# Will this change to a Trainium2 kernel pass its check?

The kernel runs 3 model parts in a row (tinyllama, hgrn, minicpm2) on the 8 cores of one Trainium2 chip. It is written with Tile and Bass and kept as a source tree under src/, which a build step joins into one file. The check builds it, runs it in the instruction-level simulator with the race detector on, and compares the outputs with a reference. The source before the change passes.

## The change

~~~diff
--- a/src/hgrn/mlp.py
+++ b/src/hgrn/mlp.py
@@ -19,7 +19,7 @@
         yield
 def down(cx, part, ring):
     nc, hid, n = cx.nc, cx["hid2" + part.name], part.n
-    out = cx.tile("part2", [128, 8, 2, n], BF16)
+    out = cx.tile("part2", [128, 8, 2, n], BF16, part.name)
     nc.gpsimd.memset(out[:, OWNERS:], 0.0)
     for s in range(OWNERS):
         ps = cx.bank([128, 2, n], F32, ring)
@@ -49,7 +49,7 @@
     nc.vector.tensor_tensor(out=pre[:].rearrange("p s i t -> p (s i) t"), in0=ps[:].rearrange("p s i t -> p (s i) t"), in1=row, op=ALU.mult)
     nc.scalar.activation(out=side[:], in_=pre[:, 0], func=ACT.Silu)
     nc.vector.tensor_tensor(out=hid[:], in0=side[:], in1=pre[:, 1], op=ALU.mult)
-    out = cx.tile("part2", [128, 8, 2, n], BF16)
+    out = cx.tile("part2", [128, 8, 2, n], BF16, part.name)
     nc.gpsimd.memset(out[:, OWNERS:], 0.0)
     ps = cx.bank([128, OWNERS, 2, n], F32, (banks[1],))
     for s in range(OWNERS):
--- a/src/hgrn/plan.py
+++ b/src/hgrn/plan.py
@@ -7,10 +7,10 @@
     ("row3", 768, "gatesA", "gatesB", 2), ("gate_pre", 768, "gatesA", "gatesB", 2), ("gate_tanh", 768, "gatesA", "gatesB", 2),
     ("keep", 768, "gatesA", "gatesB", 4), ("leave", 768, "gatesA", "gatesB", 2), ("feed", 768, "gatesA", "gatesB", 4),
     ("lift2", 768, "gatesA", "gatesB", 2), ("side2", 384, "gatesA", "gatesB", 4), ("trail", 768, "gatesA", "gatesB", 4),
-    ("z", 384, "gatesA", "mix", 4), ("z_full", 3072, "upB", "proj2B"), ("z_half", 3456, "upB", "proj2B"),
-    ("xn2", 1536, "downB", "proj3", 2), ("xg2", 768, "downB", "mix", 2), ("xg2_allA", 6144, "upB", "proj3"), ("xg2_allB", 6144, "gatesB", "proj3"),
-    ("row4", 768, "mid", "proj3", 2), ("hid2", 1536, "mid", "proj3", 3),
-    ("part2", 6144, "up2", "up3", 2), ("recv2A", 6144, "gatesB", "proj3"), ("recv2T", 768, "gatesB", "proj3"), ("recv2D", 5376, "tail", "proj3"),
+    ("z", 384, "gatesA", "mix", 4), ("z_full", 3072, "upB", "tail"), ("z_half", 3456, "upB", "tail"), ("z_fullT", 384, "gatesB", "tail"), ("z_halfT", 448, "gatesB", "tail"),
+    ("xn2", 1536, "downB", "proj3", 3), ("xg2", 768, "downB", "mix", 3), ("xg2_allA", 6144, "upB", "proj3"), ("xg2_allT", 768, "gatesB", "proj3"), ("xg2_allD", 5376, "gatesB", "proj3"),
+    ("row4", 768, "mid", "proj3", 3), ("hid2", 1536, "mid", "proj3", 3),
+    ("part2A", 6144, "up2", "up3"), ("part2T", 768, "up2", "up3"), ("part2D", 5376, "up2", "up3"), ("recv2A", 6144, "gatesB", "proj3"), ("recv2T", 768, "gatesB", "proj3"), ("recv2D", 5376, "tail", "up3"),
     ("y1", 1536, "up2", "fin3"), ("x3", 100, "tail", "up3"), ("x3_all", 832, "gatesB", "qkv3"),
 ]
 def rows_192(name):
@@ -31,15 +31,14 @@
 def join_ends(cx):
     for t in cx.stream.arrived["wg2"]:
         cx.nc.scalar.copy(t[:, :, 192:256], t[:, :, 384:448])
-def _half(c):
-    every = [128, 8, 2 * c.n]
+def _part(c):
     return {
         "z": [("z_full", c.name, [128, 8, c.n], BF16), ("z_half", c.name, [128, 9, c.n], BF16)],
-        "xg2": [("xg2_all", c.name, every, BF16)],
+        "xg2": [("xg2_all", c.name, [128, 8, 2 * c.n], BF16)],
         "xg2 sums ": [("sums_all", "xg2" + c.name, [8, c.n], F32)],
-        "y1": [("dram", "y1" + c.name, [8, c.n // c.groups, c.groups * 256], BF16)],
+        "part2": [("recv2", c.name, [128, 8, 2 * c.n], BF16)],
     }
-EXCHANGES = {name + c.name: tiles for c in (A, B) for name, tiles in _half(c).items()}
-EXCHANGES |= {"part2" + c.name: [("recv2", c.name, [128, 8, 2 * c.n], BF16)] for c in (A, TAIL, BODY)}
+EXCHANGES = {name + c.name: tiles for c in (A, TAIL, BODY) for name, tiles in _part(c).items()}
+EXCHANGES |= {"y1" + c.name: [("dram", "y1" + c.name, [8, c.n // c.groups, c.groups * 256], BF16)] for c in (A, B)}
 EXCHANGES["x3"] = [("x3_all", "", [128, 8, 50], BF16)]
 
--- a/src/hgrn/project.py
+++ b/src/hgrn/project.py
@@ -1,10 +1,12 @@
 from src.common import matmul, residual
+from src.common.chunks import within
 from src.common.ctx import F32
 from src.tinyllama.project import send
-def run(cx, chunk, bank):
-    nc, y, n = cx.nc, cx["y0" + chunk.name], chunk.n
+def run(cx, chunk, whole, bank):
+    nc, n = cx.nc, chunk.n
+    y = cx["y0" + whole.name][:, :, within(chunk, whole)]
     ps = cx.bank([128, 2, n], F32, (bank,))
-    nc.tensor.matmul(ps[:], lhsT=cx["ident"][:], rhs=y[:], start=True, stop=False)
+    nc.tensor.matmul(ps[:], lhsT=cx["ident"][:], rhs=y, start=True, stop=False)
     for m in range(2):
         nc.tensor.matmul(ps[:, m], lhsT=cx["bias_o"][:, m * 128 : m * 128 + 128], rhs=cx["ones_row"][:, :n], start=False, stop=False)
     targets = [(ps[:, m], lambda k, m=m: cx.stream.ktile("wp2", k)[:, m * 128 : m * 128 + 128]) for m in range(2)]
--- a/src/hgrn/scan.py
+++ b/src/hgrn/scan.py
@@ -1,5 +1,6 @@
+from src.common.chunks import within
 from src.common.ctx import ALU, BF16, F32
-def run(cx, chunk):
+def run(cx, chunk, parts):
     nc, n, sent = cx.nc, chunk.n, []
     before = cx.live.get("trails", [None, None])
     trails = []
@@ -12,6 +13,8 @@
         sent.append(z)
         trails.append(trail)
     cx.live["trails"] = trails
-    cx.exchange.send_192("z" + chunk.name, cx["z_full" + chunk.name], cx["z_half" + chunk.name], sent[0][:], sent[1][:])
-    yield
+    for part in parts:
+        tokens, name = within(part, chunk), part.name
+        cx.exchange.send_192("z" + name, cx["z_full" + name], cx["z_half" + name], *(z[:, tokens] for z in sent))
+        yield
 
--- a/src/schedule.py
+++ b/src/schedule.py
@@ -15,8 +15,8 @@
     ("mixA", "mixB", "xg1A", "xg1B", "xg1 sums A", "xg1 sums B"),
     ("part1A", "y0gA", "y0g sums A"),
     ("zA", "part1B", "xg2A", "xg2 sums A", "y0gB", "y0g sums B"),
-    ("zB", "y0A", "xg2B", "xg2 sums B", "part2A", "y0B", "part2T", "x3"),
-    ("part2D", "m", "x4", "y1A", "y1B", "y2"),
+    ("zT", "xg2T", "xg2 sums T", "zD", "y0A", "part2T", "x3", "xg2D", "xg2 sums D", "part2A", "y0B"),
+    ("m", "x4", "part2D", "y1A", "y1B", "y2"),
 )
 ORDERED = {getattr(mybir.EngineType, e) for e in ("PE", "Activation", "DVE", "Pool", "SP")}
 ANY = tuple(range(7))
@@ -82,8 +82,8 @@
     go(up)
     cx.stream.feed("wgu2_rest")
     p2.join_ends(cx)
-    go(gates.run(cx, A, (0, 1, 2, 3, 4)), scan.run(cx, A))
-    down, projected = mlp1.down(cx, B, ANY), project2.run(cx, A, 6)
+    go(gates.run(cx, A, (0, 1, 2, 3, 4)), scan.run(cx, A, [A]))
+    down, projected = mlp1.down(cx, B, ANY), project2.run(cx, A, A, 6)
     go(down)
     turning = cache.turn(cx, lambda: cx.spare)
     cx.spare = (2, 3)
@@ -98,37 +98,38 @@
     gated = gates.run(cx, B, (0, 1, 2, 3, 4))
     cx.stream.hold(some(gated, 1))
     cx.stream.feed("wd2", "wq3")
-    go(gated, scan.run(cx, B))
+    go(gated)
+    sent = scan.run(cx, B, [TAIL, BODY])
+    some(sent, 1)
     qkv3.prepare(cx)
-    down, projected = mlp2.down(cx, A, ANY), project2.run(cx, B, 6)
-    some(up, 1)
     go(up)
-    some(down, 1)
+    projected, down = project2.run(cx, TAIL, B, 6), mlp2.down(cx, A, ANY)
+    some(projected, 1)
+    some(down, 2)
+    go(projected, sent)
+    some(down, 4)
     go(finish1.store(cx, A, 5))
-    some(down, 5)
-    some(projected, 1)
-    cx.spare = (2, 3)
-    some(turning, 4)
-    go(projected, down, finish1.store(cx, B, 5), turning)
-    tail = mlp2.few(cx, TAIL, B, mlp2.row(cx, B), (0, 1))
+    tail = mlp2.few(cx, TAIL, TAIL, mlp2.row(cx, TAIL), (0, 1))
     cx.stream.hold(some(tail, 1))
     cx.stream.feed("v_past", "wp3")
-    go(tail)
+    go(tail, turning, finish2.reduce(cx, TAIL, TAIL, 6))
+    projected = project2.run(cx, BODY, B, 5)
+    some(projected, 1)
+    go(projected, down, finish1.store(cx, B, 4))
 def minicpm2(cx):
-    body = (unit for stage in (mlp2.up(cx, BODY, B, (4, 5, 6)), mlp2.down(cx, BODY, (4, 5, 6))) for unit in stage)
-    go(finish2.reduce(cx, A, A, 6))
-    some(body, 1)
-    go(finish2.reduce(cx, TAIL, B, 6))
-    some(body, 1)
+    body = (unit for stage in (mlp2.up(cx, BODY, BODY, (4, 5, 6)), mlp2.down(cx, BODY, (4, 5, 6))) for unit in stage)
     asking = qkv3.run(cx)
     cx.stream.hold(some(asking, 1))
     cx.stream.feed("wgu3", "wd3")
+    go(mlp2.row(cx, BODY))
     some(body, 2)
     go(asking)
     scored = scores.run(cx)
     some(scored, 1)
-    go(body, scored, mix.run(cx))
-    go(project3.run(cx), finish2.store(cx, A, 4), finish2.reduce(cx, BODY, B, 5), finish2.store(cx, B, 0))
+    some(body, 2)
+    go(scored, mix.run(cx))
+    some(body, 6)
+    go(finish2.reduce(cx, A, A, 1), project3.run(cx), body, finish2.store(cx, A, 4))
     matmul.keep_warm(cx, 4096, 3)
-    go(mlp3.up(cx), mlp3.down(cx), finish3.run(cx))
+    go(mlp3.up(cx), finish2.reduce(cx, BODY, BODY, 1), finish2.store(cx, B, 2), mlp3.down(cx), finish3.run(cx))
 
~~~

## Review

The diff gives the tile part2 a per-part name in down and few of src/hgrn/mlp.py and in src/hgrn/plan.py splits some buffers into rows per part, lengthens some phase ranges and raises some copy counts. From the hunks of src/hgrn/mlp.py: which tiles do up, down, row and few allocate per part, and at which yields do they stop?

~~~text
$ cat -n src/hgrn/mlp.py | sed -n '1,70p'
1	from src.common import glu, matmul, norm
2	from src.common.chunks import within
3	from src.common.ctx import ACT, ALU, BF16, F32
4	from src.hgrn.config import D, KT, OWNERS
5	def row(cx, whole):
6	    return norm.gathered_row(cx, cx["sums_allxg2" + whole.name][:OWNERS], whole.groups, D, "row4", (7,), whole.name)
7	def up(cx, part, whole, ring, early=False):
8	    x = cx["xg2_all" + whole.name]
9	    tokens = within(part, whole)
10	    hid = cx.tile("hid2", [128, 4, part.n], BF16, part.name)
11	    ktiles = [(k, x[:, k // 2, (k % 2) * whole.n + tokens.start : (k % 2) * whole.n + tokens.stop]) for k in range(KT)]
12	    for i in range(4):
13	        ps = cx.bank([128, 2, part.n], F32, ring)
14	        for side, at in enumerate((i * 128, 512 + i * 128)):
15	            last = matmul.accumulate(cx, [(ps[:, side], lambda k, at=at: cx.stream.ktile("wgu2", k, "wgu2_rest")[:, at : at + 128])], ktiles)
16	        if early and i == 0:
17	            yield last
18	        glu.gated_pair(cx, ps[:], cx["row4" + whole.name][:, tokens], hid[:, i, :])
19	        yield
20	def down(cx, part, ring):
21	    nc, hid, n = cx.nc, cx["hid2" + part.name], part.n
22	    out = cx.tile("part2", [128, 8, 2, n], BF16)
23	    nc.gpsimd.memset(out[:, OWNERS:], 0.0)
24	    for s in range(OWNERS):
25	        ps = cx.bank([128, 2, n], F32, ring)
26	        for m in range(2):
27	            at = s * 256 + m * 128
28	            matmul.accumulate(cx, [(ps[:, m], lambda k, at=at: cx.stream.ktile("wd2", k)[:, at : at + 128])], [(k, hid[:, k, :]) for k in range(4)])
29	        (nc.scalar.copy if s % 2 else nc.vector.tensor_copy)(out[:, s], ps[:])
30	        yield
31	    _send(cx, part, out)
32	def _send(cx, part, out):
33	    recv = cx["recv2" + part.name]
34	    cx.exchange.send("part2" + part.name, [(recv[:], out[:].rearrange("p s m t -> p s (m t)"), "R p S f -> S p R f")], form="rearrange")
35	def few(cx, part, whole, scale, banks):
36	    nc, x, n, tokens = cx.nc, cx["xg2_all" + whole.name], part.n, within(part, whole)
37	    hid = cx.tile("hid2", [128, 4, n], BF16, part.name)
38	    ktiles = [(k, x[:, k // 2, (k % 2) * whole.n + tokens.start : (k % 2) * whole.n + tokens.stop]) for k in range(KT)]
39	    ps = cx.bank([128, 2, 4, n], F32, (banks[0],))
40	    for side in range(2):
41	        for i in range(4):
42	            at = side * 512 + i * 128
43	            last = matmul.accumulate(cx, [(ps[:, side, i], lambda k: cx.stream.ktile("wgu2", k, "wgu2_rest")[:, at : at + 128])], ktiles)
44	    yield last
45	    for _ in scale:
46	        pass
47	    row = cx["row4" + whole.name][:, tokens].unsqueeze(1).to_broadcast([128, 8, n])
48	    pre, side = cx.tile("pre", [128, 2, 4, n], F32), cx.tile("side", [128, 4, n], BF16)
49	    nc.vector.tensor_tensor(out=pre[:].rearrange("p s i t -> p (s i) t"), in0=ps[:].rearrange("p s i t -> p (s i) t"), in1=row, op=ALU.mult)
50	    nc.scalar.activation(out=side[:], in_=pre[:, 0], func=ACT.Silu)
51	    nc.vector.tensor_tensor(out=hid[:], in0=side[:], in1=pre[:, 1], op=ALU.mult)
52	    out = cx.tile("part2", [128, 8, 2, n], BF16)
53	    nc.gpsimd.memset(out[:, OWNERS:], 0.0)
54	    ps = cx.bank([128, OWNERS, 2, n], F32, (banks[1],))
55	    for s in range(OWNERS):
56	        for m in range(2):
57	            at = s * 256 + m * 128
58	            matmul.accumulate(cx, [(ps[:, s, m], lambda k: cx.stream.ktile("wd2", k)[:, at : at + 128])], [(k, hid[:, k, :]) for k in range(4)])
59	    nc.vector.tensor_copy(out[:, :OWNERS], ps[:])
60	    _send(cx, part, out)
61	    yield
~~~

In src/hgrn/mlp.py hid2 is allocated in up (line 10) and few (37), part2 in down (22) and few (52), and row4 by row (line 6). down yields after each of the OWNERS slices, with the send past its last yield; few sends before its last yield. Following the diff into src/hgrn/plan.py: which byte sizes, phases and copy counts do these names hold, and who shares their phases?

~~~text
$ cat -n src/hgrn/plan.py | sed -n '1,50p'
1	from src.common.chunks import A, B, BODY, TAIL
2	from src.common.ctx import BF16, F32
3	from src.common.stream import Load, by_ktiles
4	from src.hgrn.config import KT
5	BUFFERS = [
6	    ("half_bias", 8, "in", "gatesB"), ("bias_o", 512, "in", "proj2B"), ("ones_row", 384, "in", "proj2B"),
7	    ("row3", 768, "gatesA", "gatesB", 2), ("gate_pre", 768, "gatesA", "gatesB", 2), ("gate_tanh", 768, "gatesA", "gatesB", 2),
8	    ("keep", 768, "gatesA", "gatesB", 4), ("leave", 768, "gatesA", "gatesB", 2), ("feed", 768, "gatesA", "gatesB", 4),
9	    ("lift2", 768, "gatesA", "gatesB", 2), ("side2", 384, "gatesA", "gatesB", 4), ("trail", 768, "gatesA", "gatesB", 4),
10	    ("z", 384, "gatesA", "mix", 4), ("z_full", 3072, "upB", "proj2B"), ("z_half", 3456, "upB", "proj2B"),
11	    ("xn2", 1536, "downB", "proj3", 2), ("xg2", 768, "downB", "mix", 2), ("xg2_allA", 6144, "upB", "proj3"), ("xg2_allB", 6144, "gatesB", "proj3"),
12	    ("row4", 768, "mid", "proj3", 2), ("hid2", 1536, "mid", "proj3", 3),
13	    ("part2", 6144, "up2", "up3", 2), ("recv2A", 6144, "gatesB", "proj3"), ("recv2T", 768, "gatesB", "proj3"), ("recv2D", 5376, "tail", "proj3"),
14	    ("y1", 1536, "up2", "fin3"), ("x3", 100, "tail", "up3"), ("x3_all", 832, "gatesB", "qkv3"),
15	]
16	def rows_192(name):
17	    def fill(ins, t):
18	        src = ins[name]
19	        whole = src.rearrange("(c r) n -> r c n", r=192)
20	        pairs = src.rearrange("(j h r) n -> h r j n", h=2, r=192)
21	        return [(t[:, 0:8], whole[0:128]), (t[0:64, 8:12], pairs[0, 128:192]), (t[64:128, 8:12], pairs[1, 128:192])]
22	    return [([128, KT, 256], fill)]
23	_gate_up = by_ktiles(KT, 1024, 1, lambda ins: [(0, ins["hgrn_w_mgate"]), (512, ins["hgrn_w_mup"])])
24	LOADS = [
25	    Load("wg2", "upA", "gatesB", by_ktiles(KT, 640, 2, lambda ins: [(0, ins["hgrn_w_f"]), (256, ins["hgrn_w_u"]), (448, ins["hgrn_w_y"])])),
26	    Load("wp2", "upA", "proj2B", rows_192("hgrn_w_o_own")),
27	    Load("wgu2", "upA", "proj3", _gate_up[:3]),
28	    Load("wgu2_rest", "gatesA", "proj3", _gate_up[3:]),
29	    Load("wd2", "gatesB", "proj3", by_ktiles(4, 1536, 1, lambda ins: [(0, ins["hgrn_w_mdown"])])),
30	]
31	def join_ends(cx):
32	    for t in cx.stream.arrived["wg2"]:
33	        cx.nc.scalar.copy(t[:, :, 192:256], t[:, :, 384:448])
34	def _half(c):
35	    every = [128, 8, 2 * c.n]
36	    return {
37	        "z": [("z_full", c.name, [128, 8, c.n], BF16), ("z_half", c.name, [128, 9, c.n], BF16)],
38	        "xg2": [("xg2_all", c.name, every, BF16)],
39	        "xg2 sums ": [("sums_all", "xg2" + c.name, [8, c.n], F32)],
40	        "y1": [("dram", "y1" + c.name, [8, c.n // c.groups, c.groups * 256], BF16)],
41	    }
42	EXCHANGES = {name + c.name: tiles for c in (A, B) for name, tiles in _half(c).items()}
43	EXCHANGES |= {"part2" + c.name: [("recv2", c.name, [128, 8, 2 * c.n], BF16)] for c in (A, TAIL, BODY)}
44	EXCHANGES["x3"] = [("x3_all", "", [128, 8, 50], BF16)]
~~~

The src/hgrn/mlp.py lines show tiles made through cx.tile, cx.bank and indexed through cx[...], with a name argument for the part at lines 10 and 37. The question for src/common/ctx.py, the module that line 3 of src/hgrn/mlp.py imports: how does cx.tile turn a name and a part name into memory, and how are banks and live names kept?

~~~text
$ cat -n src/common/ctx.py | sed -n '1,75p'
1	from concourse import mybir
2	BF16, F32, I32 = mybir.dt.bfloat16, mybir.dt.float32, mybir.dt.int32
3	ALU, ACT = mybir.AluOpType, mybir.ActivationFunctionType
4	BANK = 2048
5	class Ctx:
6	    def __init__(self, tc, ins, outs, sbuf, psum, places):
7	        self.tc, self.nc, self.ins, self.outs = tc, tc.nc, ins, outs
8	        self.sbuf, self.psum, self.places = sbuf, psum, places
9	        self.live, self.turns = {}, {}
10	        self.pid = self.nc.sync.partition_id()
11	    def tile(self, name, shape, dtype, chunk=""):
12	        place = name + chunk if name + chunk in self.places else name
13	        offset, step, slots = self.places[place]
14	        turn = self.turns.get(place, 0)
15	        self.turns[place] = turn + 1
16	        size = 2 if dtype == BF16 else 4
17	        for n in shape[1:]:
18	            size *= n
19	        assert size <= step, f"{name}: {size} bytes in a buffer of {step}"
20	        t = self.sbuf.tile(list(shape), dtype, offset=offset + (turn % slots) * step, name=f"{name}{turn}")
21	        self.live[name + chunk] = t
22	        return t
23	    def __getitem__(self, name):
24	        return self.live[name]
25	    def bank(self, shape, dtype, ring):
26	        turn = self.turns.get(ring, 0)
27	        self.turns[ring] = turn + 1
28	        return self.psum.tile(list(shape), dtype, offset=ring[turn % len(ring)] * BANK, name=f"bank{ring[turn % len(ring)]}")
~~~

Line 12 of src/common/ctx.py prefers a place named after tile plus part, and line 20 takes slots in rotation; src/hgrn/plan.py sets phase ranges but those lines do not show how overlaps are ordered. EXCHANGES in the diff now names z, xg2 and part2 per part: which file allocates the receive tiles from EXCHANGES, and which sends use it?

~~~text
$ grep -rnE 'EXCHANGES|\.exchange|class Exchange|semaphore|GROUPS|\.places|BUFFERS' src
src/minicpm2/mix.py:39:    cx.exchange.send_192("m", cx["m_full"], cx["m_half"], mA[:], mB[:])
src/minicpm2/project.py:21:    cx.exchange.send_words("x4", cx["x4_all"], x4)
src/minicpm2/plan.py:5:BUFFERS = [
src/minicpm2/plan.py:36:EXCHANGES = {
src/minicpm2/finish.py:7:    cx.exchange.send_to_rank0("y2", recv[:], lambda r: [recv[rows, r] for rows in groups], [cx["part3"][rows] for rows in groups])
src/schedule.py:5:from src.common.exchange import Exchange
src/schedule.py:12:BUFFERS = consts.BUFFERS + p1.BUFFERS + p2.BUFFERS + p3.BUFFERS + [b for load in LOADS for b in load.buffers()]
src/schedule.py:13:EXCHANGES = p1.EXCHANGES | p2.EXCHANGES | p3.EXCHANGES
src/schedule.py:14:GROUPS = (
src/schedule.py:24:    places = arena.solve(BUFFERS)
src/schedule.py:35:            cx.exchange.finish()
src/schedule.py:47:    cx.exchange = Exchange(cx, [[(name, EXCHANGES[name]) for name in group] for group in GROUPS])
src/common/ctx.py:8:        self.sbuf, self.psum, self.places = sbuf, psum, places
src/common/ctx.py:12:        place = name + chunk if name + chunk in self.places else name
src/common/ctx.py:13:        offset, step, slots = self.places[place]
src/common/stream.py:20:        self.ring = [cx.tc.alloc_semaphore(f"weights{i}") for i in range(RING)]
src/common/stream.py:29:        cx, semaphore = self.cx, self.ring[self.turn % RING]
src/common/stream.py:35:        with cx.tc.tile_critical(name="load", done={(semaphore, 16 * len(parts)): [tile]}):
src/common/stream.py:38:                cx.nc.sync.dma_start(out=dst, in_=src).then_inc(semaphore, 16)
src/common/consts.py:4:BUFFERS = [
src/common/exchange.py:4:GROUPS = [list(range(8))]
src/common/exchange.py:10:class Exchange:
src/common/exchange.py:23:        self.opening = cx.tc.collective(replica_groups=GROUPS, shared_outs=landing, sems=slots, stream=f"group{self.at % 2}")
src/common/residual.py:4:from src.common.exchange import DRAM, ROWS
src/common/residual.py:17:    cx.exchange.send(name + chunk.name, [(every[:], sent[:].rearrange("p m t -> p (m t)"), ROWS)])
src/common/residual.py:25:    cx.exchange.send(f"{name} sums {chunk.name}", [(cx["sums_all" + name + chunk.name][:], sums[:], "R p f -> S (R p) f")])
src/common/residual.py:36:    cx.exchange.send_to_rank0(name + chunk.name, every[:, :, :], lambda r: [every[r]], [own[:].rearrange("p g c -> p (g c)")])
src/tinyllama/mlp.py:56:    cx.exchange.send("part1" + chunk.name, [(recv[:], part[:].rearrange("p s m t -> p s (m t)"), "R p S f -> S p R f")], form="rearrange")
src/tinyllama/plan.py:5:BUFFERS = [
src/tinyllama/plan.py:52:EXCHANGES = {name + c.name: tiles for c in (A, B) for name, tiles in _half(c).items()}
src/tinyllama/attention.py:3:from src.common.exchange import ROWS
src/tinyllama/attention.py:59:    cx.exchange.send("mix" + chunk.name, [(cx["mix_all" + chunk.name][:], mixT[:].rearrange("p m t -> p (m t)"), ROWS)])
src/hgrn/mlp.py:34:    cx.exchange.send("part2" + part.name, [(recv[:], out[:].rearrange("p s m t -> p s (m t)"), "R p S f -> S p R f")], form="rearrange")
src/hgrn/plan.py:5:BUFFERS = [
src/hgrn/plan.py:42:EXCHANGES = {name + c.name: tiles for c in (A, B) for name, tiles in _half(c).items()}
src/hgrn/plan.py:43:EXCHANGES |= {"part2" + c.name: [("recv2", c.name, [128, 8, 2 * c.n], BF16)] for c in (A, TAIL, BODY)}
src/hgrn/plan.py:44:EXCHANGES["x3"] = [("x3_all", "", [128, 8, 50], BF16)]
src/hgrn/finish.py:19:    cx.exchange.send_words("x3", cx["x3_all"], x3)
src/hgrn/scan.py:15:    cx.exchange.send_192("z" + chunk.name, cx["z_full" + chunk.name], cx["z_half" + chunk.name], sent[0][:], sent[1][:])
~~~

The diff hunks of src/schedule.py regroup the exchange names and move the units of the hgrn layer. The question for the top of src/schedule.py: what are the groups near line 15, and in which order do the stages run before hgrn in the old source?

~~~text
$ cat -n src/schedule.py | sed -n '1,80p'
1	from concourse import bass, mybir
2	from src.common import arena, consts, matmul, vectors
3	from src.common.chunks import A, B, BODY, TAIL
4	from src.common.ctx import BF16, F32, Ctx
5	from src.common.exchange import Exchange
6	from src.common.stream import Stream
7	from src.common.weave import run as go, some
8	from src.tinyllama import plan as p1, inputs, qkv as qkv1, attention, project as project1, mlp as mlp1, finish as finish1
9	from src.hgrn import plan as p2, gates, scan, project as project2, mlp as mlp2, finish as finish2
10	from src.minicpm2 import plan as p3, cache, qkv as qkv3, scores, mix, project as project3, mlp as mlp3, finish as finish3
11	LOADS = p1.LOADS + p2.LOADS + p3.LOADS
12	BUFFERS = consts.BUFFERS + p1.BUFFERS + p2.BUFFERS + p3.BUFFERS + [b for load in LOADS for b in load.buffers()]
13	EXCHANGES = p1.EXCHANGES | p2.EXCHANGES | p3.EXCHANGES
14	GROUPS = (
15	    ("mixA", "mixB", "xg1A", "xg1B", "xg1 sums A", "xg1 sums B"),
16	    ("part1A", "y0gA", "y0g sums A"),
17	    ("zA", "part1B", "xg2A", "xg2 sums A", "y0gB", "y0g sums B"),
18	    ("zB", "y0A", "xg2B", "xg2 sums B", "part2A", "y0B", "part2T", "x3"),
19	    ("part2D", "m", "x4", "y1A", "y1B", "y2"),
20	)
21	ORDERED = {getattr(mybir.EngineType, e) for e in ("PE", "Activation", "DVE", "Pool", "SP")}
22	ANY = tuple(range(7))
23	def run(tc, ins, outs):
24	    places = arena.solve(BUFFERS)
25	    with tc.tile_pool(name="arena", bufs=1) as sbuf, tc.psum_pool(name="banks", bufs=1) as psum:
26	        cx = Ctx(tc, dict(ins), outs, sbuf, psum, places)
27	        owned = bass.ds((cx.pid % 6) * 256, 256)
28	        for name in ("hgrn_w_o", "minicpm2_w_o"):
29	            cx.ins[name + "_own"] = cx.ins[name][:, owned]
30	        cx.stream = Stream(cx, LOADS)
31	        with tc.manual_schedule(engines=ORDERED):
32	            start(cx)
33	            hgrn(cx, tinyllama(cx))
34	            minicpm2(cx)
35	            cx.exchange.finish()
36	def start(cx):
37	    consts.warm(cx)
38	    consts.identity(cx, "ident", BF16)
39	    consts.identity(cx, "ident32", F32)
40	    inputs.load_angles(cx)
41	    inputs.load(cx)
42	    cx.stream.feed("wo1")
43	    cx.stream.feed("wgu1", count=10)
44	    inputs.load_own(cx)
45	    vectors.load(cx)
46	    cx.stream.feed("wgu1")
47	    cx.exchange = Exchange(cx, [[(name, EXCHANGES[name]) for name in group] for group in GROUPS])
48	def tinyllama(cx):
49	    qkv1.run(cx)
50	    consts.build(cx)
51	    attention.run(cx, {1: lambda: attention.send(cx, A), 2: lambda: attention.send(cx, B)})
52	    vectors.turn(cx)
53	    gates.prepare(cx)
54	    p1.join_ends(cx)
55	    first, second = project1.run(cx, A, 0), project1.run(cx, B, 1)
56	    some(first, 1)
57	    some(second, 1)
58	    go(first, second)
59	    up, scale = mlp1.up_by_rows(cx, A), mlp1.row(cx, A)
60	    cx.stream.hold(some(up, 1))
61	    cx.stream.feed("wd1", "wg2", "wp2", "wgu2", "k_past")
62	    some(up, 6)
63	    some(scale, 1)
64	    some(up, 3)
65	    go(scale)
66	    some(up, 4)
67	    scale, down = mlp1.row(cx, B), mlp1.down(cx, A, ANY)
68	    some(scale, 1)
69	    go(up)
70	    up = mlp1.up(cx, B, early=True)
71	    some(up, 1)
72	    go(scale)
73	    some(up, 2)
74	    go(down)
75	    return up
76	def hgrn(cx, up):
77	    summed = finish1.reduce(cx, A, 6)
78	    some(up, 2)
79	    some(summed, 1)
80	    some(up, 1)
~~~

The grep showed one Exchange in src/common/exchange.py:10, built at src/schedule.py:47 from the groups at lines 14 to 20, with a collective opened at line 23 that takes landing tiles and slots. Open hazards: send order inside a group, counts on shared semaphores, early landing into reused memory. Which semaphore does each send use, and what opens the next group?

~~~text
$ cat -n src/common/exchange.py | sed -n '1,80p'
1	from concourse import mybir
2	from concourse.replica_groups import get_cc_xor_peer_info
3	from src.common.ctx import F32
4	GROUPS = [list(range(8))]
5	ARMS = 256
6	FROM_ALL = "recv3"
7	DRAM = "dram"
8	SLOTS = 64
9	ROWS = "R p f -> S p R f"
10	class Exchange:
11	    def __init__(self, cx, groups):
12	        self.cx, self.groups, self.at, self.todo, self.unread = cx, groups, -1, [], {}
13	        self._open_next()
14	    def _open_next(self):
15	        self.at += 1
16	        if self.at == len(self.groups):
17	            return
18	        cx, group = self.cx, self.groups[self.at]
19	        self.todo = [name for name, _ in group]
20	        self._settle()
21	        landing = [self._landing(*tile) for _, tiles in group for tile in tiles]
22	        slots = SLOTS if self.at == 0 else 2 * len(landing)
23	        self.opening = cx.tc.collective(replica_groups=GROUPS, shared_outs=landing, sems=slots, stream=f"group{self.at % 2}")
24	        self.cc = self.opening.__enter__()
25	        self.free = list(self.cc.sems)
26	    def _landing(self, buffer, chunk, shape, dtype):
27	        cx = self.cx
28	        if buffer != DRAM:
29	            tile = cx.tile(buffer, shape, dtype, chunk)
30	            if buffer == FROM_ALL:
31	                cx.nc.gpsimd.memset(tile[:], 0.0)
32	            return tile[:]
33	        cx.live[DRAM + chunk] = cx.nc.dram_tensor(f"landing_{chunk}", list(shape), dtype)
34	        return cx[DRAM + chunk][:, :, :]
35	    def _sent(self, name):
36	        assert self.todo.pop(0) == name, name
37	        if not self.todo:
38	            self.opening.__exit__(None, None, None)
39	            self._open_next()
40	    def _settle(self, loose=2):
41	        for key in list(self.unread)[: max(len(self.unread) - loose, 0)]:
42	            cc, slot, count, sources = self.unread.pop(key)
43	            cc.wait_inc(slot, count, acquire_for_writing=sources, block_collective=True)
44	    def finish(self):
45	        self._settle(0)
46	    def send(self, name, parts, form="repeat"):
47	        assert self.todo[0] == name, (self.todo, name)
48	        self._settle(3)
49	        cc, arrived, read = self.cc, self.free.pop(), self.free.pop()
50	        total = 0
51	        for dst, src, pattern in parts:
52	            total += cc.remote_dma_broadcast_einops(dst, src, remote_sem=arrived, local_sem=read, **{form: pattern})
53	        cc.wait_inc(arrived, total, acquire=[dst for dst, _, _ in parts])
54	        count = len(parts) * self.cx.nc.gpsimd.remote_dma_broadcast_local_sem_inc
55	        self.unread[name] = (cc, read, count, [src for _, src, _ in parts])
56	        self._sent(name)
57	    def send_192(self, name, full, half, sent_full, sent_half):
58	        self.send(name, [(full, sent_full, ROWS), (half[0:64, 1:9], sent_half, ROWS), (half[64:128, 0:8], sent_half, ROWS)])
59	    def send_words(self, name, dst, src):
60	        self.send(name, [(dst[:].bitcast(F32), src[:].bitcast(F32), ROWS)])
61	    def send_to_rank0(self, name, dst, slot, src):
62	        assert self.todo[0] == name, (self.todo, name)
63	        cx, cc, arrived = self.cx, self.cc, self.free.pop()
64	        for arm in cx.tc.SwitchCoreId([mybir.EngineType.Pool], n=ARMS):
65	            rank = arm.logical % 8
66	            peer = _route(arm, rank, 0)
67	            for to, what in zip(slot(rank), src):
68	                cc.remote_dma(to, what, remote_sem=arrived, pid=peer.peer_pid, routing_id=peer.peer_routing_id, dma_engine_mask=peer.peer_dma_mask)
69	            if rank == 0:
70	                engines = len(src) * sum(bin(_route(arm, r, 0).peer_dma_mask).count("1") for r in range(8))
71	                cc.wait_inc(arrived, engines, acquire=[dst])
72	        self._sent(name)
73	def _route(arm, sender, receiver):
74	    return get_cc_xor_peer_info(arm.logical - arm.logical % 8 + sender, sender ^ receiver, node_id_4=arm.node_id_4)
~~~

In src/common/exchange.py one pool of slots serves each group, line 36 demands the listed send order, and lines 48 and 41 settle old sends. Hazards open: send order, and a bank of ring ANY (src/schedule.py:22) that the early down of A may take while the TAIL projection holds bank 6. Which units and rings follow in lines 76 to 135 of src/schedule.py?

~~~text
$ cat -n src/schedule.py | sed -n '76,136p'
76	def hgrn(cx, up):
77	    summed = finish1.reduce(cx, A, 6)
78	    some(up, 2)
79	    some(summed, 1)
80	    some(up, 1)
81	    go(summed)
82	    go(up)
83	    cx.stream.feed("wgu2_rest")
84	    p2.join_ends(cx)
85	    go(gates.run(cx, A, (0, 1, 2, 3, 4)), scan.run(cx, A))
86	    down, projected = mlp1.down(cx, B, ANY), project2.run(cx, A, 6)
87	    go(down)
88	    turning = cache.turn(cx, lambda: cx.spare)
89	    cx.spare = (2, 3)
90	    some(turning, 6)
91	    go(projected)
92	    summed, up, scale = finish1.reduce(cx, B, 6), mlp2.up(cx, A, A, (0, 1, 4, 5), early=True), mlp2.row(cx, A)
93	    some(summed, 1)
94	    some(scale, 1)
95	    some(up, 1)
96	    go(summed, scale)
97	    some(up, 1)
98	    gated = gates.run(cx, B, (0, 1, 2, 3, 4))
99	    cx.stream.hold(some(gated, 1))
100	    cx.stream.feed("wd2", "wq3")
101	    go(gated, scan.run(cx, B))
102	    qkv3.prepare(cx)
103	    down, projected = mlp2.down(cx, A, ANY), project2.run(cx, B, 6)
104	    some(up, 1)
105	    go(up)
106	    some(down, 1)
107	    go(finish1.store(cx, A, 5))
108	    some(down, 5)
109	    some(projected, 1)
110	    cx.spare = (2, 3)
111	    some(turning, 4)
112	    go(projected, down, finish1.store(cx, B, 5), turning)
113	    tail = mlp2.few(cx, TAIL, B, mlp2.row(cx, B), (0, 1))
114	    cx.stream.hold(some(tail, 1))
115	    cx.stream.feed("v_past", "wp3")
116	    go(tail)
117	def minicpm2(cx):
118	    body = (unit for stage in (mlp2.up(cx, BODY, B, (4, 5, 6)), mlp2.down(cx, BODY, (4, 5, 6))) for unit in stage)
119	    go(finish2.reduce(cx, A, A, 6))
120	    some(body, 1)
121	    go(finish2.reduce(cx, TAIL, B, 6))
122	    some(body, 1)
123	    asking = qkv3.run(cx)
124	    cx.stream.hold(some(asking, 1))
125	    cx.stream.feed("wgu3", "wd3")
126	    some(body, 2)
127	    go(asking)
128	    scored = scores.run(cx)
129	    some(scored, 1)
130	    go(body, scored, mix.run(cx))
131	    go(project3.run(cx), finish2.store(cx, A, 4), finish2.reduce(cx, BODY, B, 5), finish2.store(cx, B, 0))
132	    matmul.keep_warm(cx, 4096, 3)
133	    go(mlp3.up(cx), mlp3.down(cx), finish3.run(cx))
~~~

Lines 113 to 116 of src/schedule.py put few after the whole B projection; the diff puts the BODY projection after few, the feed of v_past and wp3 and the x3 send. bias_o, ones_row and wp2 end at proj2B in src/hgrn/plan.py while z_full moves to tail: which buffers begin at tail or just after proj2B, and how is the phase order listed?

~~~text
$ grep -rnE '"(tail|proj2B|up2|gatesB|qkv3|mid)"|offset|PHASES|slots' src
src/minicpm2/plan.py:6:    ("kT3", PAIRS * 642 * 2, "mid", "scores"),
src/minicpm2/plan.py:7:    ("h3", KT * 24 * 2, "qkv3", "qkv3"), ("flat3", 1280, "qkv3", "qkv3"), ("angles3", 128, "up2", "qkv3"),
src/minicpm2/plan.py:8:    ("rot3", 1024, "qkv3", "qkv3", 3), ("turned3", 512, "qkv3", "qkv3"), ("new_v", 128, "up2", "mix"),
src/minicpm2/plan.py:9:    ("qz", 1880, "up2", "scores"), ("own3", 48, "up2", "mix"), ("spread3", 48, "mix", "mix"),
src/minicpm2/plan.py:10:    ("p3", 1284, "scores", "mix"), ("pT3", 720, "mix", "mix"), ("p_new", 144, "up2", "mix"),
src/minicpm2/plan.py:12:    ("m_full", 384, "tail", "proj3"), ("m_half", 448, "tail", "proj3"),
src/minicpm2/plan.py:13:    ("xn3", 192, "proj3", "proj3"), ("sq3", 96, "proj3", "proj3"), ("x4", 100, "proj3", "fin3"), ("x4_all", 832, "tail", "fin3"),
src/minicpm2/plan.py:15:    ("part3", 768, "up3", "fin3"), ("y2", 768, "fin3", "fin3"), ("recv3", 6144, "tail", "fin3"),
src/minicpm2/plan.py:29:    Load("k_past", "upA", "proj2B", _past("minicpm2_k_past")),
src/minicpm2/plan.py:30:    Load("wq3", "gatesB", "qkv3", by_ktiles(KT, 320, 4, lambda ins: [(at, ins["minicpm2_w_" + x]) for at, x in ((0, "q"), (192, "k"), (256, "v"))])),
src/minicpm2/plan.py:31:    Load("v_past", "tail", "mix", _past("minicpm2_v_past")),
src/minicpm2/plan.py:32:    Load("wp3", "tail", "proj3", rows_192("minicpm2_w_o_own")),
src/minicpm2/plan.py:33:    Load("wgu3", "qkv3", "up3", by_ktiles(KT, 960, 1, lambda ins: [(0, ins["minicpm2_w_gate"]), (480, ins["minicpm2_w_up"])])),
src/minicpm2/plan.py:34:    Load("wd3", "qkv3", "up3", [([120, 4, 1536], _down)]),
src/common/transpose.py:3:    for offset, src in blocks:
src/common/transpose.py:6:        cx.nc.tensor.transpose(ps[at : at + m, offset : offset + k], src, cx["ident"][p : p + k, p : p + k])
src/common/ctx.py:13:        offset, step, slots = self.places[place]
src/common/ctx.py:20:        t = self.sbuf.tile(list(shape), dtype, offset=offset + (turn % slots) * step, name=f"{name}{turn}")
src/common/ctx.py:28:        return self.psum.tile(list(shape), dtype, offset=ring[turn % len(ring)] * BANK, name=f"bank{ring[turn % len(ring)]}")
src/common/arena.py:8:    for name, size, first, last, *slots in buffers:
src/common/arena.py:9:        step, slots = -(-size // ALIGN) * ALIGN, slots[0] if slots else 1
src/common/arena.py:10:        rows.append((step * slots, name, STAGE[first], STAGE[last], step, slots))
src/common/arena.py:23:    for total, name, first, last, step, slots in rows:
src/common/arena.py:30:        places[name] = (at, step, slots)
src/common/consts.py:20:    ("sq", 768, "proj", "tail", 2),
src/common/consts.py:21:    ("y_own", 1024, "up2", LAST, 2),
src/common/exchange.py:22:        slots = SLOTS if self.at == 0 else 2 * len(landing)
src/common/exchange.py:23:        self.opening = cx.tc.collective(replica_groups=GROUPS, shared_outs=landing, sems=slots, stream=f"group{self.at % 2}")
src/common/timeline.py:7:    "mid",
src/common/timeline.py:8:    "gatesB",
src/common/timeline.py:9:    "up2",
src/common/timeline.py:10:    "proj2B",
src/common/timeline.py:11:    "tail",
src/common/timeline.py:12:    "qkv3", "scores", "mix", "proj3",
src/tinyllama/plan.py:13:    ("xn1", 1536, "proj", "mid", 2), ("xg1", 768, "proj", "upB", 2), ("xg1_allA", 6144, "in", "upA"), ("xg1_allB", 6144, "in", "upB"),
src/tinyllama/plan.py:15:    ("part1", 6144, "upA", "gatesB"), ("recv1A", 6144, "proj", "upB"), ("recv1B", 6144, "upB", "mid"),
src/tinyllama/plan.py:16:    ("y0", 768, "upB", "up3", 2), ("y0g", 768, "upB", "tail", 2), ("y0g_allA", 6144, "upA", "gatesA"), ("y0g_allB", 6144, "upB", "gatesB"),
src/build.py:89:            self.edits.append((n.lineno, n.col_offset, n.end_col_offset, new))
src/build.py:95:                self.edit(n.lineno, n.col_offset, n.id, new)
src/build.py:103:                        self.edits.append((a.lineno, a.col_offset, a.end_col_offset, f"{a.name} as {self.prefix}{short}"))
(55 lines in all)
~~~

That grep gave the order up2, proj2B, tail in src/common/timeline.py and v_past and wp3 starting at tail, with k_past ending at proj2B. Open: v_past or wp3 over wp2, bias_o, ones_row or k_past, which the BODY projection and turning use after the feed; and part2A over a later buffer. How does src/common/arena.py sort and place the rows?

~~~text
$ grep -rnE . src/common/arena.py
1:import random
2:from src.common.timeline import STAGE
3:LIMIT = 207 * 1024
4:ALIGN = 32
5:TRIES = 4000
6:def solve(buffers):
7:    rows = []
8:    for name, size, first, last, *slots in buffers:
9:        step, slots = -(-size // ALIGN) * ALIGN, slots[0] if slots else 1
10:        rows.append((step * slots, name, STAGE[first], STAGE[last], step, slots))
11:    assert len({r[1] for r in rows}) == len(rows), "two buffers share a name"
12:    tops = []
13:    for seed in range(TRIES):
14:        shuffle = random.Random(seed)
15:        weight = {r[1]: r[0] * (r[3] - r[2] + 2) * shuffle.uniform(0.4, 1.0) for r in rows}
16:        places, top = _place(sorted(rows, key=lambda r: (-weight[r[1]], r[1])))
17:        if top <= LIMIT:
18:            return places
19:        tops.append(top)
20:    raise AssertionError(f"no room: {min(tops)}; needed by stage {_needed(rows)}")
21:def _place(rows):
22:    placed, places = [], {}
23:    for total, name, first, last, step, slots in rows:
24:        at = 0
25:        for low, high in sorted((o, o + t) for o, t, f, l in placed if f <= last and first <= l):
26:            if at + total <= low:
27:                break
28:            at = max(at, high)
29:        placed.append((at, total, first, last))
30:        places[name] = (at, step, slots)
31:    return places, max(o + t for o, t, _, _ in placed)
32:def _needed(rows):
33:    return {stage: sum(r[0] for r in rows if r[2] <= n <= r[3]) for stage, n in STAGE.items()}
~~~

Lines 13 to 18 of src/common/arena.py try random orders until everything fits, and line 25 keeps apart just buffers whose stages meet, so wp2, bias_o, ones_row and k_past may be overlaid by v_past or wp3; the lines do not give offsets. What do docs/ say on a tile made at an offset over an older tile that is read again later?

~~~text
$ grep -rnE 'offset=|overlap|released|after (its|the) release|stale|deadlock' docs
(library or docs, not printed)
~~~

The docs listing pointed to a section on offsets in docs/trainium-docs/programming-models/02-tile.md without giving its rule, so what an overlaid wp2 or k_past does stays open. The diff also passes TAIL and BODY as the whole to finish2.reduce while finish2.store keeps B and plan.py keeps one y1 slot. Which tiles does src/hgrn/finish.py read, write and send for part and whole?

~~~text
$ cat -n src/hgrn/finish.py | sed -n '1,40p'
1	from src.common import norm, residual
2	from src.common.chunks import TAIL, within
3	from src.common.ctx import ACT, BF16, F32
4	from src.hgrn.config import OWNERS
5	def reduce(cx, part, whole, bank):
6	    y = cx.live.get("y1") or cx.tile("y1", [128, 2, 384], BF16)
7	    old = cx["xn2" + whole.name][:, :, within(part, whole)]
8	    residual.reduce_received(cx, cx["recv2" + part.name], old, y[:, :, part.lo : part.lo + part.n], (bank,))
9	    if part is TAIL:
10	        _send_tail(cx, y[:, :, part.lo : part.lo + part.n])
11	    yield
12	def _send_tail(cx, y):
13	    nc = cx.nc
14	    x3, sq = cx.tile("x3", [128, 50], BF16), cx.tile("sq", [128, 2, 24], BF16)
15	    nc.gpsimd.memset(x3[:, 48:50], 0.0)
16	    nc.vector.tensor_copy(x3[:, 0:48].rearrange("p (m t) -> p m t", m=2), y)
17	    nc.scalar.activation(out=sq[:], in_=y, func=ACT.Square)
18	    norm.square_sums(cx, sq[:], 1, x3[0:24, 48:50].bitcast(F32), (7,))
19	    cx.exchange.send_words("x3", cx["x3_all"], x3)
20	def store(cx, chunk, bank):
21	    residual.store(cx, "y1", cx["y1"][:, :, chunk.lo : chunk.lo + chunk.n], chunk, cx.outs[1], OWNERS, (bank,))
22	    yield
~~~

In src/hgrn/finish.py reduce keeps one shared y1, reads xn2 of the whole and yields once, so its y1 slot is safe. Still open: overlays between wp2, bias_o, ones_row, k_past and the loads fed earlier, plus the later part2A settling. From the offsets section named before: what does Tile do in docs/trainium-docs/programming-models/02-tile.md when a tile's bytes are overlaid?

~~~text
$ grep -rnE 'offset|overlap|releas|acquire_for_writing|deadlock' docs/trainium-docs/programming-models/02-tile.md
(library or docs, not printed)
~~~

Line 48 of that page says of tiles placed by offset that the first write of one is held back until those written earlier on its bytes were used for the last time; the risk looked for here is a cycle of such a wait with the engine order. Not shown: arena offsets, the turn of ring ANY, the yields of src/hgrn/project.py and src/minicpm2/project.py. The question now: does the check confirm that no such cycle exists?

## Verdict

1. The change splits the B half of z and xg2 into TAIL and BODY, gives part2 a place per part, moves few and the TAIL reduce ahead of the BODY projection, and delays reduce A and the part2D send.
2. part2 had two rotating slots; now ctx.py:12 finds part2A, part2T and part2D as own places, and as their stages meet (up2 to up3), none reuses another's bytes. z_fullT is separate, and BODY falls back to z_full. y1 stays one tile (finish.py:6).
3. Order is asserted at exchange.py:36 and 47. zT, part2T, x3 and part2A fit the list by schedule.py and mlp.py:20-61. Whether xg2D, its sums and x4 come in one unit was not read: open.
4. Settling: exchange.py:48 leaves part2A unread until finish (line 45). Its own bytes last to up3; y2 begins at fin3 and could overlay it. Offsets are unknown: open.
5. wp2, bias_o, ones_row and k_past end at proj2B but are used after v_past and wp3 are fed. By line 48 of the offsets page an overlaying tile's first write waits for the last use of the tiles written earlier there, so the bytes are likely safe. PE likely reaches the BODY projection without those loads or x3, so likely no cycle; unproved.
6. The TAIL projection takes bank 6, and after its first unit down takes two ANY banks; whether bank 6 is still in use then, and the ring's turn, were not read. This open deadlock risk weighs most. It likely misses bank 6, so the check likely passes.

Forecast: passes.

## The check

~~~text
tile_stack_tinyllama_hgrn_minicpm2.py: 41 modules, 1421 lines
Relative error of output 0 in the simulator: 4.647e-03
Relative error of output 1 in the simulator: 6.338e-03
Relative error of output 2 in the simulator: 6.592e-03
1 passed
~~~

## What the pass rests on

The check passed, so no cycle fired. The part2A choice is taken up next: the part name at line 22 of src/hgrn/mlp.py and the rows of src/hgrn/plan.py give part2A and part2D own bytes while src/common/exchange.py:40-45 leaves part2A unread until finish. Following acquire_for_writing from exchange.py:43 into lib/concourse/tile.py: where does its wait run, and on which accesses does it act?

~~~text
$ grep -rnE 'acquire_for_writing|block_collective' lib/concourse/tile.py
(library or docs, not printed)
~~~

The grep pointed to lines 733 to 806 of lib/concourse/tile.py: with block_collective=True the wait executes on Pool, and this core's later writes of the sources named in acquire_for_writing wait. What exactly do those lines hold back, and does a tile that overlays such a source have to wait for that Pool wait as a last use?

~~~text
$ cat -n lib/concourse/tile.py | sed -n '728,806p'
(library or docs, not printed)
~~~

Lines 742 to 747 of lib/concourse/tile.py say that this core's later writes of a source named in acquire_for_writing wait, and that with block_collective=True the wait executes on Pool; that a tile laid over such a source also waits for it is likely, but not stated there. This run asks: does the changed kernel lock up at the build once part2D lies on part2A, whose settling wait src/schedule.py:35 leaves to the end?

The separate place part2D, whose stages meet those of part2A (up2 to up3), keeps the BODY slices off the bytes of part2A. After y0B opens the last group, the counting in src/common/exchange.py:40-48 leaves the xg2D sums and part2A unread; m, x4 and part2D push out just the sums, so part2A settles in finish. With both down calls on place part2A, the Pool memset of BODY's down tile needs the release of the A tile, which likely needs that settling wait, later on Pool. Tile's scheduler should refuse the build as a deadlock on a tile slot.

~~~diff
--- a/src/hgrn/mlp.py
+++ b/src/hgrn/mlp.py
@@ -19,7 +19,7 @@
         yield
 def down(cx, part, ring):
     nc, hid, n = cx.nc, cx["hid2" + part.name], part.n
-    out = cx.tile("part2", [128, 8, 2, n], BF16, part.name)
+    out = cx.tile("part2A", [128, 8, 2, n], BF16)
     nc.gpsimd.memset(out[:, OWNERS:], 0.0)
     for s in range(OWNERS):
         ps = cx.bank([128, 2, n], F32, ring)
~~~

The build should stop with a deadlock of Tile's scheduler, waiting for a tile slot or release: the part2A tile allocated for BODY likely waits for the A tile, whose last user is likely the Pool settling wait in finish.

~~~text
tile_stack_tinyllama_hgrn_minicpm2.py: 41 modules, 1421 lines
E   concourse.bass_interp.DeadlockException: Deadlock detected!
E   Tile part2A1_4143 (needed by I-4154, InstTensorCopy from src/hgrn/mlp.py:29) is waiting for a slot of tag 'offset=54592 bytes=5376 bufs=1 align_bytes=32' of pool 'arena' (bufs=1); live tiles on the bytes of that tag's free slots: part2A0_2536.
E   Tile bank5_4175 (needed by I-4176, InstMatmult from src/common/matmul.py:7) is waiting for a slot of tag 'offset=10240 bytes=2048 bufs=1 align_bytes=32' of pool 'banks' (bufs=1); all of that tag's slots are held by bank5_4145.
E   If the tiles on a line above must be live at the same time, raise bufs= for their tag or give some of them another tag.
E   If tiles on the same bytes must be live at the same time, give one of them other bytes, for example with offset= or a larger ring window.
Core 0 deadlocked waiting for tile slot part2A1_4143 (space=SB, bytes=688128, tag=Some("offset=54592 bytes=5376 bufs=1 align_bytes=32_arena_95")) in I-4154
Core 0 deadlocked waiting for tile slot part2A1_4143 (space=SB, bytes=688128, tag=Some("offset=54592 bytes=5376 bufs=1 align_bytes=32_arena_95")) in I-4164
Core 0 deadlocked waiting for tile slot bank5_4175 (space=PSUM, bytes=262144, tag=Some("offset=10240 bytes=2048 bufs=1 align_bytes=32_banks_98")) in I-4176
Core 0 deadlocked waiting for tile slot part2A1_4143 (space=SB, bytes=688128, tag=Some("offset=54592 bytes=5376 bufs=1 align_bytes=32_arena_95")) in I-4144
(cores stuck: [0]; every core's waits and its program are in check.log)
1 failed
~~~

## Why

In the changed kernel src/hgrn/plan.py gives part2A and part2D separate places, which Ctx.tile picks by part name (src/common/ctx.py:12). By src/common/exchange.py:20-48 the last group's opening, after y0B, leaves part2A unsettled, and m, x4 and part2D push out just the earlier sums, so part2A's settling wait comes in finish, after BODY's down. With BODY's down tile on part2A the build failed: Tile's scheduler reported part2A1 waiting for a slot while part2A0 was live on those bytes. That the settling wait held part2A0 is likely: the printed message names no holder, and no run isolates it.

In these runs, A and BODY sharing part2 bytes held before the change, where part2T and x3 were also sent between part2A and the last group's opening, and failed where just y0B was; separate bytes held there.

Read before the verdict: src/hgrn/mlp.py:1-70, src/hgrn/plan.py:1-50, src/common/ctx.py:1-75, src/schedule.py:1-80, src/common/exchange.py:1-80, src/schedule.py:76-136, src/hgrn/finish.py:1-40.
